# Will this change to a Trainium2 kernel pass its check?

The kernel runs 4 model parts in a row (aimv2, gmlpb, mamba370, rnnt) on the 8 cores of one Trainium2 chip. It is written with Tile and Bass and kept as a source tree under src/, which a build step joins into one file. The check builds it, runs it in the instruction-level simulator with the race detector on, and compares the outputs with a reference. The source before the change passes.

## The change

~~~diff
--- a/src/aimv2/dense.py
+++ b/src/aimv2/dense.py
@@ -3,6 +3,7 @@
 from src.aimv2.project import Own
 from src.common import vectors
 from src.common.dims import ACT, GELU, LN_EXP, SILU
+from src.common.pe import warm
 from src.common.section import finished, section
 from src.gmlpb import dense_in
 from src.gmlpb.loads import constants, order_positions
@@ -79,11 +80,9 @@
         gelued = k.act.n
         for _ in range(2):
             turned = turn.copy(nc.vector, k.dve)
-        gate_up.later_out(k, 1, (k.bank[2], k.bank[4]), sums)
-        k.act.hold(nc.tensor, gelued)
-        sums = gate_up.later(k, 2, (k.bank[6], k.bank[7]))
         last = k.pe.n
-        end = gate_up.later_out(k, 2, (k.bank[6], k.bank[7]), sums)
+        end = gate_up.later_out(k, 1, (k.bank[2], k.bank[4]), sums)
+        warm(k, k.bank[0], 1, 64)
         finished(k, "wposT", turned)
         finished(k, ["bank0", "bank1"], turned, (k.pe, last))
         finished(k, "bank2", (k.dve, end), (k.pe, last))
--- a/src/aimv2/down.py
+++ b/src/aimv2/down.py
@@ -18,16 +18,16 @@
     for f in range(lo, hi):
         for n in range(2):
             k.stream.ready(nc.tensor, f"down{n}{f // 8}")
-            last = nc.tensor.matmul(bank[D * n:D * n + D, :], k["hid"][:, f, ABC:ABC + D], k[f"down{n}{f // 8}"][:, f % 8, :], start=f == 0, stop=f == TILES - 1)
+            last = nc.tensor.matmul(bank[D * n:D * n + D, :], k["hid"][:, f, ABC:ABC + D], k[f"down{n}{f // 8}"][:, f % 8, :], start=f == lo, stop=f == hi - 1)
         if f == hi - 1:
             k.pe(last)
         if f % 2:
             yield
-def release(k):
-    for n in range(2):
-        for j in range(3):
+def release(k, *pieces):
+    for j in pieces:
+        for n in range(2):
             k.stream.release(f"down{n}{j}", k.pe, k.pe.n)
-def rest_out(k, bank, count):
+def rest_out(k, bank, count, name):
     k.pe.hold(k.nc.vector, count)
-    finished(k, "y0_1", (k.dve, k.dve(k.nc.vector.tensor_tensor(k["y0_1"][:], bank[:], k["x1_1"][:], ALU.add))))
+    finished(k, name, (k.dve, k.dve(k.nc.vector.tensor_tensor(k[name][:], bank[:], k["x1_1"][:], ALU.add))))
 
--- a/src/aimv2/gate_up.py
+++ b/src/aimv2/gate_up.py
@@ -4,7 +4,7 @@
 WHOLE = [(6, 2)]
 PART = [(8, 5), (13, 5), (18, 4)]
 GROUPS = AHEAD + WHOLE + PART
-LATER = [(8, 4), (12, 4), (16, 3), (19, 3)]
+LATER = [(8, 4), (12, 5), (17, 5)]
 FIRST, LAST, ALL = (0, ABC), (ABC, D), (0, OWN)
 def _weight(k, which, f):
     if f < 20:
--- a/src/common/outputs.py
+++ b/src/common/outputs.py
@@ -25,15 +25,14 @@
             k.nc.sync.dma_start(out=to, in_=fro)
 def gather_early(k, after):
     with k.tc.issue_after(after.ins):
-        y1, y0 = gather(k, ("y1_all", 768, 512, _tokens(k["y1"], ABC)), ("y0_all", 768, 1024, _tokens(k["y0_0"], ABC)))
-    rest, = gather(k, ("y0_rest", 512, 1024, _last(k["y0_1"])))
-    return y1, y0, rest
-def store_early(k, y1, y0, rest):
+        return gather(k, ("y1_all", 768, 512, _tokens(k["y1"], ABC)), ("y0_all", 768, 1024, _tokens(k["y0_0"], ABC)))
+def store_early(k, y1, y0):
     for lo in (0, 384):
         store(k, k.outs[1][lo:lo + 384, :], y1[lo:lo + 384, :])
     store(k, k.outs[0][0:768, :], y0[:])
+def late(k):
+    rest, = gather(k, ("y0_rest", 512, 1024, _last(k["y0_1"])))
     store(k, k.outs[0][768:1280, :], rest[:])
-def late(k):
     y2, = gather(k, ("y2_all", 512, 1024, _tokens(k["y2"], AB)))
     store(k, k.outs[2], y2[:])
     y3, = gather(k, ("y3_all", 480, 512, _halves(k["y3"])))
--- a/src/gmlpb/dense_out.py
+++ b/src/gmlpb/dense_out.py
@@ -26,22 +26,22 @@
         pe.hold(nc.vector, c)
         added = dve(nc.vector.tensor_tensor(y[:], k.bank[5][0:ABC, :], k["y0_0"][:, 0:512], ALU.add))
         finished(k, "y1", (dve, added))
-        first_sums(k, 1, k.bank[7], 12, 16)
-        rest = Feed(rest_sums(k, k.bank[0], 0, 22))
-        rest.take(5)
+        first_sums(k, 1, k.bank[7], 9, 16)
+        rest = Feed(rest_sums(k, k.bank[0], 0, 10))
+        rest.take(1)
         sent = norm_in(k, added, k.bank[6])
         finished(k, "send4", (dve, sent))
         copied = turned(k, added, k.bank[1])
         finished(k, "y1T", (k.act, copied))
-        rest.take(3)
+        rest.take(2)
         first = first_sums(k, 1, k.bank[7], 16)
         first_out(k, 1, k.bank[7], count=first)
         rest.drain()
         summed = pe.n
-        release(k)
+        release(k, 0)
         last = warm(k, k.bank[4], 1, 64)
         k.pool(nc.gpsimd.memset(k["pre"][:, :, 0:4], 0.0))
-        rest_out(k, k.bank[0], summed)
+        rest_out(k, k.bank[0], summed, "x1_1")
         finished(k, ["bank0", "bank1", "bank5", "bank6", "bank7"], (pe, summed), (dve, dve.n), (k.act, copied))
         finished(k, "bank4", (pe, last))
         behind(k)
--- a/src/gmlpb/spatial.py
+++ b/src/gmlpb/spatial.py
@@ -29,9 +29,9 @@
         for b in range(4):
             finished(k, f"bank{b}", (pe, pe.n), copied[b])
         behind(k)
-        sums = gate_up.later(k, 3, (k.bank[5], k.bank[6]))
-        gate_up.later_out(k, 3, (k.bank[5], k.bank[6]), sums)
+        sums = gate_up.later(k, 2, (k.bank[5], k.bank[6]))
+        gate_up.later_out(k, 2, (k.bank[5], k.bank[6]), sums)
         tap_diagonals(k)
-        last = first_sums(k, 1, k.bank[7], 0, 12)
+        last = first_sums(k, 1, k.bank[7], 0, 9)
         finished(k, "bank7", (pe, last))
 
--- a/src/mamba370/sequence.py
+++ b/src/mamba370/sequence.py
@@ -1,5 +1,6 @@
+from src.aimv2.down import release, rest_sums
 from src.common.lanes import Steps
-from src.common.pe import warm
+from src.common.pe import Feed, warm
 from src.common.section import behind, finished, section
 from src.mamba370 import link, steps
 from src.mamba370.mix import Mix
@@ -90,5 +91,8 @@
         finished(k, "send5_0", s.at["F0"])
         finished(k, "send5_1", s.at["F1"])
         behind(k)
-        warm(k, k.bank[7], 8)
+        s.need(nc.tensor, "behind")
+        Feed(rest_sums(k, bank[0], 10, 22)).drain()
+        release(k, 1, 2)
+        warm(k, k.bank[7], 1)
 
--- a/src/rnnt/last.py
+++ b/src/rnnt/last.py
@@ -1,3 +1,4 @@
+from src.aimv2.down import rest_out
 from src.common.dims import LN_EXP, SIGMOID
 from src.common.pe import Feed
 from src.common.section import behind, finished, section
@@ -39,6 +40,8 @@
         def after(i):
             if i == 0:
                 own.rows_out(k, 0, at["rows0"], k.bank[2])
+            if i == 1:
+                rest_out(k, k.bank[0], None, "y0_1")
             if i == 5:
                 at["added"] = own.add(k, 1, scale, (k.bank[3], k.bank[2]), at["sums"])[1]
             if i == 6:
~~~

## Review

The diff's hunk in src/aimv2/dense.py removes the hold on gelued and one later/later_out pair, moves last = k.pe.n before later_out, and adds warm on k.bank[0]. What do the lines around that hunk show about who reads and writes bank0, bank2 and bank4?

~~~text
$ cat -n src/aimv2/dense.py | sed -n '1,80p'
1	from src.aimv2 import gate_up
2	from src.aimv2.down import first_out, first_sums
3	from src.aimv2.project import Own
4	from src.common import vectors
5	from src.common.dims import ACT, GELU, LN_EXP, SILU
6	from src.common.section import finished, section
7	from src.gmlpb import dense_in
8	from src.gmlpb.loads import constants, order_positions
9	from src.gmlpb.position import Turn, pad
10	from src.mamba370 import weights
11	ISSUE = {1: "down01", 2: "win1", 4: "win2", 5: "win0"}
12	def dense(k):
13	    nc = k.nc
14	    with section(k, "aimv2_dense"):
15	        own, turn = Own(k), Turn(k)
16	        rows = constants(k, k.io[0])
17	        k.stream.issue("wzv")
18	        own.last_sums()
19	        own.sums(0)
20	        own.last_root()
21	        c = own.sums(1)
22	        k.pe.hold(nc.sync, c)
23	        k.stream.issue("wpg")
24	        ready = [own.last_turn(k.bank[6])]
25	        own.root()
26	        turn.tiles(k.bank[4:6])
27	        for lane, c in ready:
28	            lane.hold(nc.tensor, c)
29	        gate_up.ahead(k, 0, (k.bank[0], k.bank[1]))
30	        ready += own.turn((k.bank[7], k.bank[6]))
31	        gate_up.ahead(k, 1, (k.bank[2], k.bank[3]))
32	        k.stream.take(nc.vector)
33	        nc.scalar.preload_act_table_set(SILU)
34	        for _ in range(2):
35	            copied = turn.copy(nc.scalar, k.act)
36	        def behind(g):
37	            if g == 0:
38	                vectors.turn(k, k.bank[6:8])
39	                pad(k, nc.vector, k.dve, "wposT")
40	            if g in ISSUE:
41	                k.stream.issue(ISSUE[g])
42	            if g == 1:
43	                weights.halves(k)
44	            if 2 <= g <= 4:
45	                weights.fold(k, g - 2)
46	        ready = gate_up.gate_up(k, ready, behind)
47	        nc.scalar.preload_act_table_set(LN_EXP)
48	        k.act(nc.scalar.activation(k["hf"][:], k["hdt"][:, 1, :], ACT.Exp))
49	        copied[0].hold(nc.tensor, copied[1])
50	        k.dve.hold(nc.tensor, ready)
51	        halves = [(k.bank[b], slice(256 * i, 256 * i + 256)) for i, b in enumerate((0, 4))]
52	        counts = [first_sums(k, 0, bank, cols=cols) for bank, cols in halves]
53	        turn.tiles([k.bank[b] for b in (5, 7, 3, 6)])
54	        sums = gate_up.later(k, 0, (k.bank[1], k.bank[2]))
55	        ready = dense_in.norm_in(k, [lambda i=i, h=h: first_out(k, 0, *h, counts[i]) for i, h in enumerate(halves)], k.bank[4])
56	        k.stream.issue("down11")
57	        nc.scalar.preload_act_table_set(GELU)
58	        left = gate_up.later_out(k, 0, (k.bank[1], k.bank[2]), sums)
59	        for engine, lane in ((nc.scalar, k.act), (nc.scalar, k.act), (nc.vector, k.dve), (nc.vector, k.dve)):
60	            copied = turn.copy(engine, lane)
61	        k.io[0].hold(nc.tensor, rows)
62	        k.io[0].hold(nc.vector, rows)
63	        done = dense_in.second_half(k, ready, [k.bank[b] for b in (0, 4, 1)], left)
64	        nc.scalar.preload_act_table_set(LN_EXP)
65	        c = dense_in.norm_second(k, done)
66	        ready = dense_in.rstd_second(k, c)
67	        send = dense_in.scale_second(k, ready)
68	        finished(k, "gvn", (k.dve, send))
69	        nc.scalar.preload_act_table_set(GELU)
70	        banks = [k.bank[b] for b in (3, 6, 7, 5)]
71	        copied[0].hold(nc.tensor, copied[1])
72	        k.act.hold(nc.tensor, done[0])
73	        counts = dense_in.first_half(k, banks)
74	        k.act.hold(nc.tensor, done[2])
75	        turn.tiles(k.bank[0:2])
76	        sums = gate_up.later(k, 1, (k.bank[2], k.bank[4]))
77	        order_positions(k)
78	        dense_in.gelu_first(k, counts, banks)
79	        gelued = k.act.n
80	        for _ in range(2):
~~~

src/aimv2/dense.py line 75 puts turn.tiles on k.bank[0:2], line 82 of the diff context has two turn.copy on nc.vector, and the new warm writes k.bank[0] after them; those lines did not show what orders the PE behind the copies. What do Turn.tiles, Turn.copy and pad in src/gmlpb/position.py, imported at line 9, read, write and wait on?

~~~text
$ cat -n src/gmlpb/position.py | sed -n '1,50p'
1	from src.common.dims import A, AB, ABC, BF16
2	def pad(k, engine, lane, name):
3	    return lane(engine.memset(k[name][ABC:128], 0.0))
4	def permute(k, tiles):
5	    g = k.nc.gpsimd
6	    for t in tiles:
7	        name = f"wp{t // 4}"
8	        k.stream.ready(g, name)
9	        src, out = k[name][:, t % 4, :], k[f"wpp{t}"]
10	        g.tensor_copy(out[:, :, 0:A].rearrange("p c (i j) -> p c i j", i=10), src[:, 0:480].rearrange("p (i c j) -> p c i j", i=10, c=8))
11	        g.tensor_copy(out[:, :, A:AB], src[:, 480:512].rearrange("p (c r) -> p c r", c=8))
12	        c = k.pool(g.tensor_copy(out[:, :, AB:ABC], src[:, 512:768].rearrange("p (c r) -> p c r", c=8)))
13	        if t % 4 == 3:
14	            k.stream.release(name, k.pool, c)
15	class Turn:
16	    def __init__(self, k):
17	        self.k, self.done, self.open = k, 0, []
18	    def tiles(self, banks):
19	        k = self.k
20	        for bank in banks:
21	            ps, t = bank[:].bitcast(BF16)[0:ABC, 0:768].rearrange("p (c t) -> p c t", c=8), self.done
22	            for c in range(8):
23	                last = k.nc.tensor.transpose(ps[:, c], k[f"wpp{t}"][:, c, :], k["ident"][0:ABC, 0:ABC])
24	            self.open.append((t, ps, k.pe(last)))
25	            self.done += 1
26	    def copy(self, engine, lane):
27	        k = self.k
28	        t, ps, count = self.open.pop(0)
29	        k.pe.hold(engine, count)
30	        copy = engine.copy if engine is k.nc.scalar else engine.tensor_copy
31	        return lane, lane(copy(k["wposT"][0:ABC, :, ABC * t:ABC * t + ABC], ps))
~~~

Those lines of src/aimv2/dense.py did not show where later_out waits. The new warm comes from src/common/pe.py, as the diff's import says. What does warm write in the bank, which rows and columns, does it hold on anything, and how does Feed drive a generator?

~~~text
$ cat -n src/common/pe.py | sed -n '1,60p'
1	from src.common.dims import ALU, BF16
2	def mm(k, out, lhsT, rhs, start, stop=False):
3	    return k.nc.tensor.matmul(out, lhsT, rhs, start=start, stop=stop, skip_group_check=True)
4	def flip(k, bank, src, n, tiles, width=128):
5	    step = 1024 // tiles
6	    ps = bank[:].bitcast(BF16).rearrange("p (t n) -> p t n", n=step)
7	    for t in range(tiles):
8	        last = k.nc.tensor.transpose(ps[0:width, t, 0:n], src[:, width * t:width * t + width], k["ident"][0:n, 0:n])
9	    return ps[0:width, :, 0:n], k.pe(last)
10	def flip_out(k, out, view, count, cols=None):
11	    k.pe.hold(k.nc.vector, count)
12	    if cols is None:
13	        return k.dve(k.nc.vector.tensor_copy(out, view))
14	    tiles = view.shape[1]
15	    for t in range(tiles):
16	        c = k.dve(k.nc.vector.tensor_scalar(out[:, t, :], view[:, t, :], cols[:, t:t + 1], cols[:, tiles + t:tiles + t + 1], ALU.mult, ALU.add))
17	    return c
18	class Feed:
19	    def __init__(self, *pieces):
20	        self.queue = list(pieces)
21	    def add(self, *pieces):
22	        self.queue += pieces
23	    def take(self, n=1):
24	        for i in range(n):
25	            while self.queue:
26	                try:
27	                    next(self.queue[0])
28	                    break
29	                except StopIteration:
30	                    self.queue.pop(0)
31	            else:
32	                return i
33	        return n
34	    def drain(self):
35	        while self.take():
36	            pass
37	def warm(k, bank, n, columns=512):
38	    for _ in range(n):
39	        last = k.nc.tensor.matmul(bank[:, 0:columns], k["ones"][:], k["ones"][:, 0:1].to_broadcast([128, columns]), start=True, stop=True)
40	    return k.pe(last)
~~~

position.py lines 20-31 showed PE transposes into the bank and a copy held only on the PE count; pe.py lines 37-40 showed warm writing columns 0:64 of all rows with no hold. So the hazard is warm overwriting bank0 before the copy reads it. Does later_out in src/aimv2/gate_up.py, called between them, hold nc.tensor on anything, and which ranges does LATER index?

~~~text
$ cat -n src/aimv2/gate_up.py | sed -n '1,80p'
1	from src.common.dims import ABC, ACT, ALU, D, OWN
2	from src.common.lanes import Ring
3	AHEAD = [(0, 3), (3, 3)]
4	WHOLE = [(6, 2)]
5	PART = [(8, 5), (13, 5), (18, 4)]
6	GROUPS = AHEAD + WHOLE + PART
7	LATER = [(8, 4), (12, 4), (16, 3), (19, 3)]
8	FIRST, LAST, ALL = (0, ABC), (ABC, D), (0, OWN)
9	def _weight(k, which, f):
10	    if f < 20:
11	        name = f"{('gate', 'up')[which]}{f // 4}"
12	        return name, k[name][:, :, 128 * (f % 4):128 * (f % 4) + 128]
13	    return "gu5", k["gu5"][:, which, :, 128 * (f - 20):128 * (f - 20) + 128]
14	def _sums(k, pair, tiles, tokens, width, free=True):
15	    (f0, cnt), (t0, n) = tiles, tokens
16	    for f in range(f0, f0 + cnt):
17	        counts = []
18	        for which in range(2):
19	            name, w = _weight(k, which, f)
20	            k.stream.ready(k.nc.tensor, name)
21	            at = width * (f - f0) + (t0 if width == OWN else 0)
22	            for kt in range(8):
23	                last = k.nc.tensor.matmul(pair[which][:, at:at + n], w[:, kt, :], k["h2T"][:, kt, t0:t0 + n], start=kt == 0, stop=kt == 7)
24	            if f == f0 + cnt - 1 or f % 4 == 3:
25	                counts.append(k.pe(last))
26	        if free and (f % 4 == 3 or f == 21):
27	            for m in ("gate", "up") if f < 20 else ():
28	                k.stream.release(f"{m}{f // 4}", k.pe, k.pe.n)
29	            if f == 21:
30	                k.stream.release("gu5", k.pe, k.pe.n)
31	    return counts
32	def ahead(k, g, pair):
33	    _sums(k, pair, AHEAD[g], LAST, OWN, False)
34	def later(k, g, pair):
35	    return _sums(k, pair, LATER[g], LAST, D)
36	def later_out(k, g, pair, counts):
37	    nc, (f0, cnt) = k.nc, LATER[g]
38	    view = [p[:, 0:D * cnt].rearrange("p (i t) -> p i t", t=D) for p in pair]
39	    th, part = k["dth"][:, 0:cnt], k["dpart"][:, 0:cnt]
40	    k.pe.hold(nc.scalar, counts[0])
41	    k.dve.hold(nc.scalar)
42	    c = k.act(nc.scalar.activation(th, view[0], ACT.Tanh, scale=0.5))
43	    k.act.hold(nc.vector, c)
44	    k.dve(nc.vector.scalar_tensor_tensor(part, th, 1.0, view[0], ALU.add, ALU.mult))
45	    k.pe.hold(nc.vector, counts[1])
46	    k.dve.hold(nc.vector)
47	    return k.dve(nc.vector.scalar_tensor_tensor(k["hid"][:, f0:f0 + cnt, ABC:OWN], part, 0.5, view[1], ALU.mult, ALU.mult))
48	def gate_up(k, ready, behind):
49	    nc, act, dve, hid = k.nc, k.act, k.dve, k["hid"]
50	    banks = Ring([(k.bank[2 * i], k.bank[2 * i + 1]) for i in range(2)])
51	    for lane, c in ready:
52	        lane.hold(nc.tensor, c)
53	    sg_read = {}
54	    for g, (f0, cnt) in enumerate(GROUPS):
55	        pair = banks.take(nc.tensor)
56	        tokens, width = (FIRST, OWN) if g < 2 else (ALL, OWN) if g < 3 else (FIRST, ABC)
57	        read = _sums(k, pair, (f0, cnt), tokens, width, g < 3)
58	        sg = k[f"sg{g % 2}"][:].rearrange("p i t -> p (i t)")[:, 0:width * cnt].rearrange("p (i t) -> p i t", t=width)
59	        view = [p[:, 0:width * cnt].rearrange("p (i t) -> p i t", t=width) for p in pair]
60	        k.pe.hold(nc.scalar, read[0])
61	        if g >= 2:
62	            dve.hold(nc.scalar, sg_read[g - 2])
63	        c = act(nc.scalar.activation(sg, view[0], ACT.Silu))
64	        act.hold(nc.vector, c)
65	        k.pe.hold(nc.vector, read[1])
66	        sg_read[g] = dve(nc.vector.tensor_tensor(hid[:, f0:f0 + cnt, 0:width], sg, view[1], ALU.mult))
67	        banks.give((act, c), (dve, sg_read[g]))
68	        behind(g)
69	    return dve.n
~~~

The warm lines did not show whether a bank access inside a section is ordered by Tile itself or only by holds. The files in the diff import section, behind and finished from src/common/section.py. Which lines mention section, finished and behind in src/common/section.py?

~~~text
$ grep -rnE 'def |wait|tile_critical|sem|class ' src/common/section.py
3:def section(k, name):
8:    with k.tc.tile_critical(name=name, done=done):
13:                done.setdefault((lane.sem, count), []).append(tensor[:])
16:                done.setdefault((lane.sem, lane.n), [])
18:def finished(k, names, *at):
21:def behind(k):
~~~

gate_up.py lines 36-47 showed later_out holding nc.scalar and nc.vector and no nc.tensor; lines 39 and 7 index dth and dpart by a count that becomes 5. The section.py grep showed tile_critical at line 8. What do the whole lines of section.py show about ordering inside and at the end of a section?

~~~text
$ cat -n src/common/section.py | sed -n '1,40p'
1	from contextlib import contextmanager
2	@contextmanager
3	def section(k, name):
4	    for lane in k.lanes:
5	        lane.restart()
6	    k.stream.restart()
7	    k.used, k.early, done = {}, {}, {}
8	    with k.tc.tile_critical(name=name, done=done):
9	        yield
10	        ends = [(lane, lane.n) for lane in k.lanes if lane.n and lane not in k.loose]
11	        for tensor_name, tensor in k.used.items():
12	            for lane, count in k.early.get(tensor_name, ends):
13	                done.setdefault((lane.sem, count), []).append(tensor[:])
14	        for lane in k.lanes:
15	            if lane.n:
16	                done.setdefault((lane.sem, lane.n), [])
17	    k.used = None
18	def finished(k, names, *at):
19	    for n in [names] if isinstance(names, str) else names:
20	        k.early[n] = at
21	def behind(k):
22	    t = k["scrap"]
23	    k.dve(k.nc.vector.memset(t[0:1, 0:1], 0.0))
24	    k.act(k.nc.scalar.copy(t[32:33, 0:1], k["eps"][32:33, :]))
25	    if k.pool.n:
26	        k.pool.hold(k.nc.gpsimd)
27	        k.pool(k.nc.gpsimd.memset(t[64:65, 0:1], 0.0))
~~~

Neither gate_up.py nor the section.py grep showed how a lane counts and holds; gate_up.py line 2 imports from src/common/lanes.py. What do hold without a count, hold with None, and a lane call do there, and does a lane call add any wait on nc.tensor?

~~~text
$ cat -n src/common/lanes.py | sed -n '1,75p'
1	class Lane:
2	    def __init__(self, tc, name):
3	        self.sem, self.n, self.seen = tc.alloc_semaphore(name), 0, {}
4	    def restart(self):
5	        self.n, self.seen = 0, {}
6	    def __call__(self, inst, by=1):
7	        inst.then_inc(self.sem, by)
8	        self.n += by
9	        return self.n
10	    def dma(self, inst):
11	        return self(inst, 16)
12	    def hold(self, engine, count=None):
13	        count = self.n if count is None else count
14	        if count > self.seen.get(engine.engine, 0):
15	            engine.wait_ge(self.sem, count)
16	            self.seen[engine.engine] = count
17	class Ring:
18	    def __init__(self, items):
19	        self.items, self.turn = list(items), -1
20	        self.credit = [None] * len(self.items)
21	    def take(self, *engines):
22	        self.turn += 1
23	        credit = self.credit[self.turn % len(self.items)]
24	        for lane, count in credit or ():
25	            for engine in engines:
26	                lane.hold(engine, count)
27	        return self.items[self.turn % len(self.items)]
28	    def give(self, *credit):
29	        self.credit[self.turn % len(self.items)] = credit
30	class Steps:
31	    def __init__(self, k):
32	        self.k, self.at, self.reader = k, {}, {}
33	    def need(self, engine, *names):
34	        for name in names:
35	            lane, count = self.at[name]
36	            lane.hold(engine, count)
37	    def mark(self, name, lane, inst):
38	        self.at[name] = (lane, lane(inst))
39	    def take(self, engine, buffer, reader):
40	        if buffer in self.reader:
41	            self.need(engine, self.reader[buffer])
42	        self.reader[buffer] = reader
~~~

gate_up.py lines 39-47 showed dth and dpart sliced to cnt, now 5, and hid read by rest_sums in the diff at later sections; their sizes and lifetimes were not shown. Where over src are dth, dpart, hid, x1_1, y0_1 and the down pieces of the stream named?

~~~text
$ grep -rnE '"(dth|dpart|hid|x1_1|y0_1|y0_rest|down[01][012])"|f"down|\bdpart\b|\bx1_1\b' src
src/aimv2/down.py:7:        k.stream.ready(nc.tensor, f"down{n}{f // 8}")
src/aimv2/down.py:8:        last = nc.tensor.matmul(bank[0:ABC, cols], k["hid"][:, f, 0:ABC], k[f"down{n}{f // 8}"][:, f % 8, cols], start=f == 0, stop=f == TILES - 1)
src/aimv2/down.py:20:            k.stream.ready(nc.tensor, f"down{n}{f // 8}")
src/aimv2/down.py:21:            last = nc.tensor.matmul(bank[D * n:D * n + D, :], k["hid"][:, f, ABC:ABC + D], k[f"down{n}{f // 8}"][:, f % 8, :], start=f == 0, stop=f == TILES - 1)
src/aimv2/down.py:29:            k.stream.release(f"down{n}{j}", k.pe, k.pe.n)
src/aimv2/down.py:32:    finished(k, "y0_1", (k.dve, k.dve(k.nc.vector.tensor_tensor(k["y0_1"][:], bank[:], k["x1_1"][:], ALU.add))))
src/aimv2/project.py:15:        k.dve.hold(nc.scalar, k.dve(nc.vector.tensor_tensor(k["x1_1"][:], k.bank[2][:], k["xo_1"][:], ALU.add)))
src/aimv2/project.py:16:        self.squared = k.act(nc.scalar.activation(k["h2_1"][:], k["x1_1"][:], ACT.Square, scale=1 / 32, accum_out=st[:, 4:5]))
src/aimv2/project.py:34:        self.last_scaled = k.dve(nc.vector.scalar_tensor_tensor(k["h2_1"][:], k["x1_1"][:], st[:, 5:6], k["gm_1"][:], ALU.mult, ALU.mult))
src/aimv2/plan.py:32:    "x1_1": (W + 4096, [128, 512], F32),
src/aimv2/plan.py:37:    "y0_1": (W + 14400, [128, 512], BF16),
src/aimv2/plan.py:39:    "hid": (W + 32768, [128, 22, OWN], BF16),
src/aimv2/plan.py:42:    "dth": (W + 15488, [128, 5, D], BF16),
src/aimv2/plan.py:43:    "dpart": (W + 55968, [128, 5, D], F32),
src/aimv2/dense.py:11:ISSUE = {1: "down01", 2: "win1", 4: "win2", 5: "win0"}
src/aimv2/dense.py:56:        k.stream.issue("down11")
src/aimv2/loads.py:14:DOWN = [[(f"down{n}{j}", [128, 8, 512], _down(n, j, cnt)) for j, cnt in enumerate((8, 8, 6))] for n in range(2)]
src/aimv2/gate_up.py:39:    th, part = k["dth"][:, 0:cnt], k["dpart"][:, 0:cnt]
src/aimv2/gate_up.py:47:    return k.dve(nc.vector.scalar_tensor_tensor(k["hid"][:, f0:f0 + cnt, ABC:OWN], part, 0.5, view[1], ALU.mult, ALU.mult))
src/aimv2/gate_up.py:49:    nc, act, dve, hid = k.nc, k.act, k.dve, k["hid"]
src/common/outputs.py:29:    rest, = gather(k, ("y0_rest", 512, 1024, _last(k["y0_1"])))
~~~

section.py line 8 showed the body inside tc.tile_critical, lanes.py lines 12-16 showed that only hold emits wait_ge, and plan.py line 42 showed dth with 5 entries on its second axis, which closes the cnt of 5. Whether Tile itself orders accesses inside tile_critical was not shown. What do docs say about tile_critical and waits inside it?

~~~text
$ grep -rnE 'tile_critical|critical section|inside a critical' docs
(library or docs, not printed)
~~~

02-tile.md line 118 says a critical body is raw and Tile puts no waits between the instructions in it, so none of Tile's orders warm behind the copy of bank0 in dense.py. Open: bank0 and s.need(nc.tensor, "behind") in src/mamba370/sequence.py, from the diff's second hunk there, at 91-98 of the changed file. Who uses bank[0] in that section, and where is "behind" marked?

~~~text
$ cat -n src/mamba370/sequence.py | sed -n '30,97p'
30	        p.evac("0", *act)
31	        steps.parts(k, s, bank[7])
32	        steps.rows(k, s, bank[7])
33	        p.evac("1", *act)
34	        p.conv("2", bank[3])
35	        steps.rows_out(k, s, bank[7])
36	        p.conv("3", bank[4])
37	        p.tanh("2")
38	        mix.spread(0)
39	        p.silu("2")
40	        mix.spread(1)
41	        p.tanh("3")
42	        mix.cut(0)
43	        p.conv("1", bank[3], "U2")
44	        p.silu("3")
45	        mix.near(0)
46	        mix.cut(1)
47	        p.conv("0", bank[4], "U3")
48	        p.tanh("1")
49	        mix.near(1)
50	        link.links(k, s, [bank[2], bank[0], bank[7]])
51	        p.silu("1")
52	        p.tanh("0")
53	        p.dense("z1", bank[1], "E1")
54	        link.diagonal(k, s)
55	        mix.far(0)
56	        p.silu("0")
57	        link.behind(k, s)
58	        mix.acc = bank[3:5]
59	        mix.spread(2)
60	        mix.skip(0, "U1")
61	        link.turn_values(k, s, bank[7], "behind")
62	        mix.far(1)
63	        mix.cut(2)
64	        mix.join(0)
65	        mix.spread(3)
66	        mix.skip(1, "U0")
67	        p.dense("z0", bank[2], "behind")
68	        k.stream.release("wf", k.pe, k.pe.n)
69	        p.tanh("z1")
70	        link.values(k, s, bank[7])
71	        mix.near(2)
72	        mix.product(0)
73	        mix.cut(3)
74	        mix.join(1)
75	        mix.far(2)
76	        mix.product(1)
77	        p.silu("z1")
78	        p.tanh("z0")
79	        mix.near(3)
80	        mix.join(2)
81	        mix.far(3)
82	        mix.product(2)
83	        p.silu("z0")
84	        mix.finish(0)
85	        mix.join(3)
86	        mix.product(3)
87	        mix.finish(1)
88	        finished(k, "pre", s.at["C0"])
89	        finished(k, "bmd", (k.io[0], rows))
90	        finished(k, "send5_0", s.at["F0"])
91	        finished(k, "send5_1", s.at["F1"])
92	        behind(k)
93	        warm(k, k.bank[7], 8)
~~~

sequence.py line 50 hands bank[0] to link.links in its list; line 57 calls link.behind and line 61 passes "behind" to link.turn_values, but these lines did not show the marking nor bank0's last reader. In src/mamba370/link.py, which lines mark or need "behind", and how does link.links use its banks?

~~~text
$ grep -rnE 'behind|def links|def turn_values|def diagonal|banks|def values|s\.mark\(|s\.need\(|s\.at\[' src/mamba370/link.py
3:def links(k, s, banks):
5:    s.places = ((banks[0], 0), (banks[1], 0), (banks[2], 0), (banks[1], 384))
6:    s.need(nc.tensor, "U2", "U3")
9:        s.mark(f"L{a}", k.pe, nc.tensor.matmul(bank[:, at:at + T - t0], k["u"][:, 2, t0:t0 + 128], k["u"][:, 3, t0:T], start=True, stop=True))
10:def diagonal(k, s):
11:    s.need(k.nc.vector, "L3")
14:    s.mark("diagonal", k.dve, last)
15:def behind(k, s):
16:    s.need(k.nc.scalar, "diagonal")
21:    s.mark("behind", k.act, last)
22:def turn_values(k, s, bank, *after):
24:    s.need(nc.tensor, "U0", "U1", *after)
28:    s.mark("V", k.pe, last)
29:def values(k, s, bank):
31:    s.need(nc.vector, "V", "dtc")
33:    s.mark("vd", k.dve, nc.vector.tensor_tensor(k["vd"][:].rearrange("p r h e -> p (r h) e"), bank[:].bitcast(BF16).rearrange("p (g e) -> p g e", e=64), dt, ALU.mult))
~~~

link.py line 21 marks "behind" on k.act after "diagonal", and line 5 places two links in banks[1], which is bank0; that act is its last reader was not shown. Open too: down01, down11, down02, down12 released only in the later section. Where over src are stream pieces issued, and do the rows say which piece reuses a slot held longer?

~~~text
$ grep -rnE 'stream\.(issue|take|release)\(|class Stream|def (issue|take|ready|release|restart)\(|wz|ISSUE|[Ss]lot' src
src/aimv2/down.py:26:def release(k):
src/aimv2/down.py:29:            k.stream.release(f"down{n}{j}", k.pe, k.pe.n)
src/aimv2/project.py:27:                k.stream.release(f"wo{j}", k.pe, c)
src/aimv2/dense.py:11:ISSUE = {1: "down01", 2: "win1", 4: "win2", 5: "win0"}
src/aimv2/dense.py:17:        k.stream.issue("wzv")
src/aimv2/dense.py:23:        k.stream.issue("wpg")
src/aimv2/dense.py:32:        k.stream.take(nc.vector)
src/aimv2/dense.py:40:            if g in ISSUE:
src/aimv2/dense.py:41:                k.stream.issue(ISSUE[g])
src/aimv2/dense.py:56:        k.stream.issue("down11")
src/aimv2/attention.py:42:        k.stream.issue("up4")
src/aimv2/scores.py:7:    def take(self, name, reader):
src/aimv2/attend.py:9:        self.k, self.s, self.scores, self.pairs, self.slot = k, s, scores, 0, {}
src/aimv2/attend.py:13:        pair = self.slot[b, g] = PAIRS[self.pairs % 2]
src/aimv2/attend.py:23:        for i, bank in enumerate(self.slot[b, g]):
src/aimv2/attend.py:30:        for i, bank in enumerate(self.slot[b, g]):
src/aimv2/attend.py:31:            slot = (2 * g + i + 2 * b) % PT
src/aimv2/attend.py:32:            s.take(nc.scalar, f"pT{slot}", f"P{b}_{g}")
src/aimv2/attend.py:33:            last = nc.scalar.activation(k[f"pT{slot}"][:, 0:n], k.bank[bank][:, 0:n], ACT.Exp, scale=SCALE)
src/aimv2/gate_up.py:28:                k.stream.release(f"{m}{f // 4}", k.pe, k.pe.n)
src/aimv2/gate_up.py:30:                k.stream.release("gu5", k.pe, k.pe.n)
src/common/stream.py:4:class Stream:
src/common/stream.py:5:    def __init__(self, k, loads, slots):
src/common/stream.py:7:        self.lane = [Lane(k.tc, f"slot{s}") for s in range(SLOTS)]
src/common/stream.py:8:        self.slot = {load[0]: s for load, s in zip(loads, slots, strict=True)}
src/common/stream.py:13:    def restart(self):
src/common/stream.py:15:    def take(self, engine):
src/common/stream.py:17:        s = self.slot[name]
src/common/stream.py:25:    def issue(self, upto):
src/common/stream.py:27:        while upto not in self.holder.values() or self.holder[self.slot[upto]] != upto:
src/common/stream.py:29:            t, lane = self.take(k.nc.sync), self.lane[self.slot[name]]
src/common/stream.py:34:    def ready(self, engine, *names):
src/common/stream.py:37:                self.lane[self.slot[name]].hold(engine, self.arrival[name])
src/common/stream.py:38:    def release(self, name, lane, count, last=True):
src/common/stream.py:39:        s = self.slot[name]
src/common/lanes.py:4:    def restart(self):
src/common/lanes.py:21:    def take(self, *engines):
src/common/lanes.py:39:    def take(self, engine, buffer, reader):
src/common/pe.py:23:    def take(self, n=1):
src/gmlpb/dense_in.py:67:        k.stream.release(f"win{j}", pe, pe.n)
(63 lines in all)
~~~

The last list showed release calls and stream.py line 25, but neither the slot table nor the reuse of down01 to down12, so the slot hazard stays open. It is weighed below the bank0 hazard. Does the changed kernel fail there?

## Verdict

1. The change adds warm on bank0 in aimv2_dense, takes out one later pair, and moves tiles 10 to 21 of the 22 in rest_sums into mamba370/sequence.py.
2. bank0 (weighs most): dense.py line 75 transposes into bank0 and bank1. position.py lines 21-31: the copy waits for the PE and reads rows 0:ABC of the 768 BF16 columns. pe.py line 39: warm writes columns 0:64 of the same bank with no hold. Between them gate_up.py lines 40-46 hold nc.scalar and nc.vector, not nc.tensor. Between the instructions of a critical body no wait comes from Tile (02-tile.md line 118), and lanes.py line 15 is where a hold emits its wait. Before, the PE work after the copies was in bank6 and bank7. Nothing orders the copy's read before warm's write: it fires.
3. The removed hold on gelued guarded bank6 and bank7, whose later group has left this section; closed here.
4. dth and dpart have 5 entries on the second axis (plan.py lines 42-43), enough for cnt 5; closed for size.
5. bank0 in sequence.py: link.py line 21 marks "behind" on k.act after "diagonal"; the last reader was not read, so this is open, likely safe.
6. Slot reuse of the later down pieces, and the lifetimes of hid, x1_1 and y0_1: open, weighed as smaller risks because their deciding lines were not read.
7. Outcome: data race.

Forecast: data race.

## The check

~~~text
tile_stack_aimv2_gmlpb_mamba370_rnnt.py: 49 modules, 2099 lines
E   concourse.bass_interp.WorkerRaceCondition: Worker process crashed during simulation: 1 (exit code 1), 2 (exit code 1), 3 (exit code 1), 4 (exit code 1), 5 (exit code 1), 6 (exit code 1), 7 (exit code 1), 8 (exit code 1)
E   Worker 1 raised bass_rust.PsumBankConflict: PSUM bank conflict (core 0): PE WRITE(bank0) and the earlier DVE READ(bank0) both use PSUM bank 0, partitions 0-31, and nothing orders them: the earlier instruction is DVE instruction #156 and engine PE is only synchronized with DVE instructions through #145. Two engines may not access one 2048-byte PSUM bank within the same 32-partition quadrant at the same time, reads included and whether or not their bytes overlap (here partitions 0-95 on DVE and 0-127 on PE): the bank is one single-ported RAM per partition and the hardware does not arbitrate. On trn2 the NEFF runs to completion and NRT reports TRAINIUM_NC_ERROR_TYPE_PSUM_COLLISION (NRT_EXEC_COMPLETED_WITH_ERR, code 1004), a colliding read can return corrupted data and a colliding Activation or DVE write is mostly dropped; measured for every pairing of a PE write, an Activation read or write and a DVE read or write in one block, clean across quadrants and across banks. Order the two with a semaphore wait, or put them on different banks. (neuron-cc's scheduler fences such pairs, in a 
E   Prior Instruction I-2343 : DVE TensorCopy wait:S[pe]>=165 out=[dt.bfloat16@timed_kernel/wposT_1441_set+576:[[6144, 96], [768, 8], [1, 96]]] in=[dt.bfloat16@bank0_set:[[1024, 96], [1, 768]]]  update:S[dve]++1 layer=timed_kernel
E   Current Instruction I-2354 :  PE Matmult out=[dt.float32@bank0_set:[[512, 128], [1, 64]]] in=[dt.bfloat16@timed_kernel/ones_101_set:[[128, 128], [0, 64]], dt.bfloat16@timed_kernel/ones_101_set:[[128, 128], [1, 128]]] start_tensor_calc=True stop_tensor_calc=True tile_size=(128, 128) tile_position=(0, 0)  update:S[pe]++1 layer=timed_kernel
E   Prior READ AP: PhysicalAccessPattern(ap=[[1024, 96], [1, 768]], offset=0, dtype=dt.bfloat16, dynamic_ap_info=None, memref='bank0', memsetref='bank0_set', shape_register=None, bass_ap=None)
E   Current WRITE AP: PhysicalAccessPattern(ap=[[512, 128], [1, 64]], offset=0, dtype=dt.float32, dynamic_ap_info=None, memref='bank0', memsetref='bank0_set', shape_register=None, bass_ap=None)
E   Prior Instruction Traceback:
E     File "test_sim_stack_aimv2_gmlpb_mamba370_rnnt.py", line 1161, in test_tile_stack_aimv2_gmlpb_mamba370_rnnt
E       _rtest()
E     File "test_sim_stack_aimv2_gmlpb_mamba370_rnnt.py", line 867, in test_tile_stack_aimv2_gmlpb_mamba370_rnnt
E       _ret = tile_stack_aimv2_gmlpb_mamba370_rnnt_kernel(tc, ins, outs)
E     File "src/main.py:26, in tile_stack_aimv2_gmlpb_mamba370_rnnt_kernel
E       schedule__run(k)
E     File "src/schedule.py:28, in schedule__run
E       aimv2_dense__dense(k)
E     File "src/aimv2/dense.py:82, in aimv2_dense__dense
E       turned = turn.copy(nc.vector, k.dve)
E     File "src/gmlpb/position.py:31, in copy
E       return lane, lane(copy(k["wposT"][0:common_dims__ABC, :, common_dims__ABC * t:common_dims__ABC * t + common_dims__ABC], ps))
E   Current Instruction Traceback:
E     File "test_sim_stack_aimv2_gmlpb_mamba370_rnnt.py", line 1161, in test_tile_stack_aimv2_gmlpb_mamba370_rnnt
E       _rtest()
E     File "test_sim_stack_aimv2_gmlpb_mamba370_rnnt.py", line 867, in test_tile_stack_aimv2_gmlpb_mamba370_rnnt
E       _ret = tile_stack_aimv2_gmlpb_mamba370_rnnt_kernel(tc, ins, outs)
E     File "src/main.py:26, in tile_stack_aimv2_gmlpb_mamba370_rnnt_kernel
E       schedule__run(k)
E     File "src/schedule.py:28, in schedule__run
E       aimv2_dense__dense(k)
E     File "src/aimv2/dense.py:85, in aimv2_dense__dense
E       common_pe__warm(k, k.bank[0], 1, 64)
E     File "src/common/pe.py:39, in common_pe__warm
E       last = k.nc.tensor.matmul(bank[:, 0:columns], k["ones"][:], k["ones"][:, 0:1].to_broadcast([128, columns]), start=True, stop=True)
E   (The other workers' errors are in this exception's `raised`, and on stderr.)
1 failed
~~~

## Finding the cause

The check answered that the PE matmul of warm at dense.py line 85 conflicts on bank0 with the vector copy of line 82, DVE instruction 156, while the PE is ordered only through DVE instruction 145. What do lines 70 to 95 show now of turned, of last, and of the counts published for bank0 and bank1?

~~~text
$ cat -n src/aimv2/dense.py | sed -n '70,95p'
70	        nc.scalar.preload_act_table_set(GELU)
71	        banks = [k.bank[b] for b in (3, 6, 7, 5)]
72	        copied[0].hold(nc.tensor, copied[1])
73	        k.act.hold(nc.tensor, done[0])
74	        counts = dense_in.first_half(k, banks)
75	        k.act.hold(nc.tensor, done[2])
76	        turn.tiles(k.bank[0:2])
77	        sums = gate_up.later(k, 1, (k.bank[2], k.bank[4]))
78	        order_positions(k)
79	        dense_in.gelu_first(k, counts, banks)
80	        gelued = k.act.n
81	        for _ in range(2):
82	            turned = turn.copy(nc.vector, k.dve)
83	        last = k.pe.n
84	        end = gate_up.later_out(k, 1, (k.bank[2], k.bank[4]), sums)
85	        warm(k, k.bank[0], 1, 64)
86	        finished(k, "wposT", turned)
87	        finished(k, ["bank0", "bank1"], turned, (k.pe, last))
88	        finished(k, "bank2", (k.dve, end), (k.pe, last))
89	        finished(k, "bank3", (k.act, gelued), (k.pe, last))
~~~

dense.py lines 82-87 answered: turned is the lane and count of the last copy, and bank0 is published at turned and at last, which line 83 takes before the warm of line 85. Which engine writes bank0 first in src/gmlpb/spatial.py, whose hunk is in the diff?

~~~text
$ cat -n src/gmlpb/spatial.py | sed -n '1,40p'
1	from src.aimv2 import gate_up
2	from src.aimv2.down import first_sums
3	from src.common.dims import ABC
4	from src.common.section import behind, finished, section
5	from src.gmlpb.config import TILE
6	from src.mamba370.weights import tap_diagonals
7	def spatial(k):
8	    nc, pe = k.nc, k.pe
9	    with section(k, "gmlpb_spatial"):
10	        recv, wposT, one = k["recv2"], k["wposT"], k["ones"]
11	        row = slice(64, 65)
12	        copied, started = [], False
13	        for q in range(2):
14	            for th in range(2):
15	                ps = k.bank[2 * q + th]
16	                for c in range(8):
17	                    mm = nc.tensor.matmul(ps[0:ABC, 0:384], recv[:, c, TILE * q:TILE * q + TILE], wposT[:, c, 384 * th:384 * th + 384], start=c == 0, stop=False)
18	                    if not started:
19	                        started = True
20	                        pe.hold(nc.sync, pe(mm))
21	                        k.stream.issue("wout1")
22	                n = pe(nc.tensor.matmul(ps[0:ABC, 0:384], one[row, 0:ABC], k["brow"][row, 384 * th:384 * th + 384], start=False, stop=True))
23	                engine, lane = (nc.vector, k.dve) if th else (nc.scalar, k.act)
24	                pe.hold(engine, n)
25	                copy = engine.tensor_copy if th else engine.copy
26	                copied.append((lane, lane(copy(k[f"send3_{q}"][:, 4 * th:4 * th + 4, :], ps[0:ABC, 0:384].rearrange("p (c t) -> p c t", c=4)))))
27	        for q in range(2):
28	            finished(k, f"send3_{q}", copied[2 * q], copied[2 * q + 1])
29	        for b in range(4):
30	            finished(k, f"bank{b}", (pe, pe.n), copied[b])
31	        behind(k)
32	        sums = gate_up.later(k, 2, (k.bank[5], k.bank[6]))
33	        gate_up.later_out(k, 2, (k.bank[5], k.bank[6]), sums)
34	        tap_diagonals(k)
35	        last = first_sums(k, 1, k.bank[7], 0, 9)
36	        finished(k, "bank7", (pe, last))
~~~

spatial.py line 17 answered: the PE itself writes bank0 first there, so its own order covers a warm count missing from the publication of bank0. What remains is the missing wait inside dense.py between line 82 and line 85. Does a hold of nc.tensor on turned remove the conflict, and does the check then show any further one?

The message names a PE write of bank0 by warm, pe.py line 39, called at dense.py line 85, against the DVE read of bank0 by turn.copy, dense.py line 82 and position.py line 31. The transposes of dense.py line 76 fill bank0 and bank1, and the vector copy of bank0 waits for the PE count 165. The PE has waited on DVE only through instruction 145, while the copy is instruction 156. Between the copies and warm, later_out holds nc.scalar and nc.vector, never nc.tensor, and warm holds nothing; Tile puts no wait between two instructions of one tile_critical body. The added warm line set it off: the old later group there was given bank6 and bank7.

~~~diff
--- a/src/aimv2/dense.py
+++ b/src/aimv2/dense.py
@@ -82,6 +82,7 @@
             turned = turn.copy(nc.vector, k.dve)
         last = k.pe.n
         end = gate_up.later_out(k, 1, (k.bank[2], k.bank[4]), sums)
+        turned[0].hold(nc.tensor, turned[1])
         warm(k, k.bank[0], 1, 64)
         finished(k, "wposT", turned)
         finished(k, ["bank0", "bank1"], turned, (k.pe, last))
~~~

The PE waits for the second vector copy, which follows the first in DVE order, so the bank0 conflict should go away. The copies wait only for earlier PE transposes, so no cycle arises here. The check likely passes; slot reuse and tile lifetimes for the moved down pieces were not read.

~~~text
tile_stack_aimv2_gmlpb_mamba370_rnnt.py: 49 modules, 2100 lines
Relative error of output 0 in the simulator: 3.362e-03
Relative error of output 1 in the simulator: 5.368e-03
Relative error of output 2 in the simulator: 7.170e-03
Relative error of output 3 in the simulator: 8.425e-03
1 passed
~~~

## Why

In src/aimv2/dense.py, turn.tiles has the PE transpose into bank0 and bank1, and two turn.copy calls have DVE copy them into wposT. The change then calls warm, a PE matmul that writes bank0. Each copy waits for its transposes, but nothing made the PE wait for the copies: later_out in between holds nc.scalar and nc.vector, and warm holds nothing. The failing run reported a PsumBankConflict on bank0: the copy was DVE instruction 156, and the PE was synchronized only through 145. The hold of nc.tensor on turned before warm was the only edit, and that run passed, which isolates the cause. In these runs, a PE write to bank0 after turn.copy's read of it failed without a PE wait for that read and held with one; the source before the change had no such write there.

Read before the verdict: src/aimv2/dense.py:1-80, src/gmlpb/position.py:1-50, src/common/pe.py:1-60, src/aimv2/gate_up.py:1-80, src/common/section.py:1-40, src/common/lanes.py:1-75, src/mamba370/sequence.py:30-97.
